# Will this change to a Trainium2 kernel pass its check?

The kernel runs 3 model parts in a row (ditxl, bertb, codegen350) on the 8 cores of one Trainium2 chip. It is written with Tile and Bass and kept as a source tree under src/, which a build step joins into one file. The check builds it, runs it in the instruction-level simulator with the race detector on, and compares the outputs with a reference. The source before the change passes.

## The change

~~~diff
--- a/src/codegen350/ff.py
+++ b/src/codegen350/ff.py
@@ -2,27 +2,32 @@
 from src.common.kernel import ACT
 from src.codegen350 import config as c
 HID, SHARE, SUM = 3, (4, 5), 6
-def up(k):
-    t, s, pe, act = k.t, k.s, k.pe, k.act
+def up(k, first, last_chunk):
+    t, s, pe = k.t, k.s, k.pe
     ps = k.bank(HID)[:, : 4 * c.B].rearrange("p (m b) -> p m b", m=4)
-    for m in range(4):
+    if first == 0:
+        pe.wait_ge(s.late_f, 32)
+    for m in range(first, last_chunk):
         for j in range(c.KC):
             last = pe.matmul(ps[:, m, :], t.c_wup[:, j, 128 * m : 128 * m + 128], t.c_hT[:, j, :], start=j == 0, stop=j == c.KC - 1)
-    last.then_inc(s.cf_pe, 1)
-    act.wait_ge(s.cf_pe, 1)
+    if last_chunk == 4:
+        last.then_inc(s.cf_pe, 1)
 def gelu(k):
     t, s = k.t, k.s
     ps = k.bank(HID)[:, : 4 * c.B].rearrange("p (m b) -> p m b", m=4)
+    k.act.wait_ge(s.cf_pe, 1)
     for m in range(4):
         k.act.activation(t.c_hid[:, m, :], ps[:, m, :], ACT.Gelu_apprx_tanh, bias=t.b_cols[:, 62 + m : 63 + m]).then_inc(s.cf_act, 1)
-def share(k):
-    t, s, pe, act, dve = k.t, k.s, k.pe, k.act, k.dve
+def share_start(k):
+    t, s, pe = k.t, k.s, k.pe
     pe.wait_ge(s.cl_dve, 13)
     for a in range(2):
         o, at = k.bank(SHARE[a])[: c.B, :], slice(512 * a, 512 * a + 512)
         pe.matmul(o, t.c_fr[:], t.c_bdn[:, at], start=True, stop=False, skip_group_check=True)
         for i in range(4):
             pe.matmul(o[:, 128 * i : 128 * i + 128], t.c_xm[:, (4 * a + i) % c.XC, :], t.ident[:], start=False, stop=False, skip_group_check=True)
+def share(k):
+    t, s, pe, act, dve = k.t, k.s, k.pe, k.act, k.dve
     for a in range(2):
         o, at = k.bank(SHARE[a])[: c.B, :], slice(512 * a, 512 * a + 512)
         for m in range(4):
--- a/src/codegen350/load.py
+++ b/src/codegen350/load.py
@@ -9,7 +9,7 @@
     return tile[:], src.rearrange("b h (p two) e -> (h p) b (two e)", two=2)
 def keys(k, i):
     issue(k, c.KEYS[i], [piece(k, "k_past", i, (k.t.c_k0, k.t.c_k1, k.t.c_k2, k.t.c_k3)[i])])
-COUNTS = {"late_f": 32, "late_v": 96}
+COUNTS = {"late_v": 96}
 def qkv(k):
     for i, n in enumerate("qkv"):
         k.sp.dma_start(k.t.c_wqkv[:, i], k.ins["codegen350_w_" + n].rearrange("(k p) n -> p k n", p=128)).then_inc(k.s.late_q, 16)
--- a/src/ditxl/down.py
+++ b/src/ditxl/down.py
@@ -3,7 +3,7 @@
 from src.common.stream import RING
 from src.ditxl import config as c
 BANKS = ((0, 4, 5), (1, 2, 3))
-SUM_BANKS = ((6, 7, 6), (1, 2, 3))
+SUM_BANKS = ((6, 7, 6), (1, 2, 1))
 def down(k, u, first, last_chunk):
     t, s, pe, dve = k.t, k.s, k.pe, k.dve
     if first == 0:
@@ -39,10 +39,10 @@
     pe.wait_ge(getattr(s, f"x_ff_{u}{p}"), exchange.RECV)
     if u == 0:
         pe.wait_ge(s.up_act, 5)
-        if p == 2:
-            pe.wait_ge(s.rd_dve, 4)
     else:
         pe.wait_ge(s.dn_dve, 18)
+    if p == 2:
+        pe.wait_ge(s.rd_dve, 10 * u + 4)
     for r in range(8):
         mm = pe.matmul(ps, t.ident[:], (t.d_pr0, t.d_pr1)[u][:, r, f, :], start=r == 0, stop=r == 7)
     mm.then_inc(s.rd_pe, 1)
--- a/src/plan.py
+++ b/src/plan.py
@@ -41,10 +41,10 @@
 assert received_end <= EARLY_AT + 2 * 6912 and k0_end <= MIDDLE_AT and weights_end <= k0_at and over_wo_end <= ff_at and k1_end <= ff_at + 10368
 assert c_acts_end <= k2_at and acts_end <= FIRST_AT, (c_acts_end - k2_at, acts_end - FIRST_AT)
 assert FREE >= 0, FREE
-LOADED = {"late_f": {"c_wup", "c_wdn"}, "late_v": {"c_v0", "c_v1", "c_v2", "c_v3", "c_wo"}}
-LATE = LOADED["late_f"] | LOADED["late_v"]
-NEW = {"c_nmax", "c_mrow", "c_ps", "c_dd", "c_u", "c_mix", "c_hid", "c_part", "b_out"}
+LOADED = {"late_v": {"c_v0", "c_v1", "c_v2", "c_v3", "c_wo"}}
+LATE = LOADED["late_v"]
+NEW = {"c_nmax", "c_mrow", "c_ps", "c_dd", "c_u", "c_mix", "c_part", "b_out"}
 SUM = {"c_part", "c_pr", "c_blk", "c_y", "ident"}
 FIRST = {n for n, *_ in PLAN} - LATE - NEW - SUM | {"ident"}
-SECOND = NEW | LATE | {"c_sb", "c_nm", "c_p", "c_xm", "c_z", "c_v", "c_hT", "c_hrow", "c_fr", "c_bdn", "ones", "ident", "b_cols", "b_y"}
+SECOND = NEW | LATE | {"c_sb", "c_nm", "c_p", "c_xm", "c_z", "c_v", "c_hid", "c_wdn", "c_hrow", "c_fr", "c_bdn", "ones", "ident", "b_y"}
 
--- a/src/schedule.py
+++ b/src/schedule.py
@@ -85,21 +85,27 @@
     k.pe.wait_ge(k.s.bd_act, 5)
     k.pe.wait_ge(k.s.ro_act, 1)
     keys.turns(k, 6, (6, 7, 0))
+    k.pe.wait_ge(k.s.ro_act, 2)
+    keys.turns(k, 9, (4,))
+    k.pe.wait_ge(k.s.cr_dve, rot.COLUMNS)
+    keys.turns(k, 10, (5,))
     keys.turned(k, k.pe, 9)
+    keys.turns(k, 11, (6,))
+    keys.turned(k, k.pe, 12)
     down.residual(k, 1)
 def codegen350(k):
     cqkv.ln_start(k)
     down.down(k, 1, 7, 9)
     cqkv.ln_end(k)
-    k.pe.wait_ge(k.s.cl_act, 2)
+    k.pe.wait_ge(k.s.cr_dve, rot.ROT)
     k.pe.wait_ge(k.s.dn_dve, 18)
-    keys.turns(k, 9, (6, 7, 3))
-    k.pe.wait_ge(k.s.cr_dve, rot.ROT)
-    k.pe.wait_ge(k.s.ro_act, 2)
     cqkv.products(k)
-    keys.turned(k, k.pe, 12)
+    k.act.preload_act_table(ACT.Gelu_apprx_tanh)
+    cff.up(k, 0, 2)
+    scores.scores(k)
+    cff.up(k, 2, 4), cff.gelu(k)
+    k.act.preload_act_table_set("natural_log_exp_and_others")
     k.pe.wait_ge(k.s.cq_dve, 4)
-    scores.scores(k)
     for p in range(3):
         down.total(k, 1, p)
     out.rows(k, 1)
@@ -107,11 +113,10 @@
     scores.maximum(k)
     k.pe.wait_ge(k.s.ro_act, 4)
     bout.rows(k)
-    cff.up(k)
     scores.exps(k)
+    cff.share_start(k)
     k.pe.wait_ge(k.s.br_act, 1)
     scores.values(k)
-    cff.gelu(k)
     cff.share(k)
 def program(k):
     tc, nc, s, t = k.tc, k.nc, k.s, k.t
~~~

## Review

The change reorders the codegen350 phase and alters release sets in src/plan.py and the total banks in src/ditxl/down.py. What does src/schedule.py hold around these regions?

~~~text
$ cat -n src/schedule.py | sed -n '1,80p'
1	from concourse import mybir
2	from src.bertb import ff, qkv as bqkv
3	from src.bertb import heads as bheads
4	from src.bertb import oproj as boproj
5	from src.bertb import out as bout
6	from src.codegen350 import ff as cff
7	from src.codegen350 import keys, rot, scores
8	from src.codegen350 import qkv as cqkv
9	from src import stream_order as stream
10	from src.codegen350.load import COUNTS
11	from src.plan import FIRST, LOADED, SECOND, SUM
12	from src.common import exchange, setup
13	from src.common.warm import warm
14	from src.ditxl import columns, down, heads, ln1, load, mod, oproj, out, own, qkv, up
15	BF, ACT = mybir.dt.bfloat16, mybir.ActivationFunctionType
16	def first_vectors(k):
17	    mod.silu(k)
18	    load.short_rows(k)
19	    columns.first_biases(k, 6)
20	    mod.first(k, 7)
21	    load.late_rows(k)
22	def start(k):
23	    k.act.preload_act_table_set("exp_and_others")
24	    setup.constants(k)
25	    load.early(k)
26	    qkv.fixed(k)
27	    mod.cond(k, 7)
28	    k.act.preload_act_table_set("natural_log_exp_and_others")
29	    ln1.ln1(k, lambda: first_vectors(k), lambda: mod.first_total(k, 7))
30	    mod.apply_first(k)
31	def ditxl(k):
32	    heads.run(k)
33	    oproj.send_mix(k)
34	    mod.second_total(k, 4)
35	    own.own_rows(k, 4)
36	    bqkv.columns(k, 4)
37	    oproj.project(k, 0), oproj.ln2_start(k, 0), oproj.ln2_end(k, 0), oproj.send_h2(k, 0)
38	    oproj.project(k, 1)
39	    up.up(k, 0)
40	    oproj.ln2_start(k, 1)
41	    up.up(k, 1)
42	    oproj.ln2_end(k, 1), oproj.send_h2(k, 1)
43	    k.act.preload_act_table(ACT.Gelu_apprx_tanh)
44	    up.up(k, 2)
45	    bqkv.fixed(k)
46	    down.residual(k, 0)
47	    down.down(k, 0, 0, 6)
48	    down.down(k, 0, 6, 9)
49	    down.total(k, 0, 0), bqkv.hand_over(k, 0)
50	    down.total(k, 0, 1), bqkv.hand_over(k, 1)
51	    for m in range(3):
52	        up.late(k, m, m + 1), up.gelu(k, 1, m, m + 1)
53	    k.act.preload_act_table_set("natural_log_exp_and_others")
54	def bertb(k):
55	    bqkv.products(k), bqkv.empty(k)
56	    bheads.run(k, lambda: (down.total(k, 0, 2), boproj.residual(k)))
57	    boproj.send_mix(k, 8)
58	    up.late(k, 3, 1)
59	    k.pe.wait_ge(k.s.at_mix, 8)
60	    keys.turns(k, 0, (0, 4, 5))
61	    keys.turned(k, k.pe, 3)
62	    boproj.project(k)
63	    up.late(k, 4, 2)
64	    boproj.ln_start(k)
65	    k.pe.wait_ge(k.s.up_act, 8)
66	    keys.turns(k, 3, (3,))
67	    boproj.ln_end(k)
68	    k.act.preload_act_table(ACT.Gelu_apprx_tanh)
69	    up.gelu(k, 1, 3, 1), up.gelu(k, 1, 4, 2)
70	    keys.turned(k, k.pe, 4)
71	    ff.up(k), ff.residual(k)
72	    k.act.preload_act_table_set("natural_log_exp_and_others")
73	    keys.turns(k, 4, (6, 7))
74	    ff.down(k)
75	    rot.ranks(k), rot.masks(k)
76	    keys.turned(k, k.pe, 6)
77	    ff.ln_start(k)
78	    down.down(k, 1, 0, 2)
79	    ff.ln_end(k)
80	    cqkv.hand_over(k)
~~~

In what order do the codegen350 and program functions in the second half of src/schedule.py issue their parts?

~~~text
$ cat -n src/schedule.py | sed -n '81,160p'
81	    k.pool.wait_ge(k.s.x_hand_c, exchange.RECV)
82	    out.rows(k, 0)
83	    down.down(k, 1, 2, 7)
84	    rot.rotation(k, 5)
85	    k.pe.wait_ge(k.s.bd_act, 5)
86	    k.pe.wait_ge(k.s.ro_act, 1)
87	    keys.turns(k, 6, (6, 7, 0))
88	    keys.turned(k, k.pe, 9)
89	    down.residual(k, 1)
90	def codegen350(k):
91	    cqkv.ln_start(k)
92	    down.down(k, 1, 7, 9)
93	    cqkv.ln_end(k)
94	    k.pe.wait_ge(k.s.cl_act, 2)
95	    k.pe.wait_ge(k.s.dn_dve, 18)
96	    keys.turns(k, 9, (6, 7, 3))
97	    k.pe.wait_ge(k.s.cr_dve, rot.ROT)
98	    k.pe.wait_ge(k.s.ro_act, 2)
99	    cqkv.products(k)
100	    keys.turned(k, k.pe, 12)
101	    k.pe.wait_ge(k.s.cq_dve, 4)
102	    scores.scores(k)
103	    for p in range(3):
104	        down.total(k, 1, p)
105	    out.rows(k, 1)
106	def codegen350_end(k):
107	    scores.maximum(k)
108	    k.pe.wait_ge(k.s.ro_act, 4)
109	    bout.rows(k)
110	    cff.up(k)
111	    scores.exps(k)
112	    k.pe.wait_ge(k.s.br_act, 1)
113	    scores.values(k)
114	    cff.gelu(k)
115	    cff.share(k)
116	def program(k):
117	    tc, nc, s, t = k.tc, k.nc, k.s, k.t
118	    k.y0, k.y1 = nc.dram_tensor("y0_rows", [768, 1152], BF), nc.dram_tensor("y1_rows", [384, 768], BF)
119	    def store(*pairs):
120	        for arm in tc.SwitchCoreId([mybir.EngineType.SP], n=128):
121	            if arm.logical % 8 == 0:
122	                for out, src in pairs:
123	                    nc.sync.dma_start(out, src)
124	    used = lambda names: [v[:] for n, v in vars(t).items() if n in names]
125	    first = {(s.enda, 1): used(FIRST) + [k.psum[:]], (s.got0, 1): [k.y0[:, :]]}
126	    for n, tensors in LOADED.items():
127	        first[getattr(s, n), COUNTS[n]] = used(tensors)
128	    with tc.tile_critical(name="layers", done=first):
129	        stream.stream(k)
130	        start(k)
131	        ditxl(k)
132	        bertb(k)
133	        codegen350(k)
134	        k.dve.wait_ge(s.ro_act, 4)
135	        k.dve.wait_ge(s.ck_act, 6)
136	        k.dve.memset(t.c_nm[:], 0.0).then_inc(s.enda, 1)
137	        exchange.wait_rank0(k.sp, [s.x_y0_0, s.x_y0_1], 2, s.sent0, s.own0)
138	        k.sp.nop().then_inc(s.got0, 1)
139	    store((k.outs[0][:, :], k.y0[:, :]))
140	    with tc.tile_critical(name="codegen350", done={(s.end, 1): used(SECOND) + [k.psum[:]], (s.got1, 1): [k.y1[:, :]]}):
141	        codegen350_end(k)
142	        k.dve.memset(t.c_nm[:], 0.0).then_inc(s.end, 1)
143	        exchange.wait_rank0(k.sp, [s.x_y1_0], 1, s.sent1, s.own1)
144	        k.sp.nop().then_inc(s.got1, 1)
145	    with tc.tile_critical(name="sum", done={(s.end2, 1): used(SUM) + [k.psum[:]]}):
146	        cff.finish(k)
147	        k.sp.wait_ge(s.x_out, exchange.RECV)
148	        k.sp.nop().then_inc(s.end2, 1)
149	        k.pool.wait_ge(s.sent, 10 * exchange.SENT)
150	        k.pool.wait_ge(s.sent_h2, 6 * exchange.SENT)
151	        k.pool.wait_ge(s.sent_ff, 6 * exchange.SENT)
152	    store((k.outs[2].rearrange("t (r f) -> t r f", r=8), t.c_y[:]), (k.outs[1][:, :], k.y1[:, :]))
~~~

The first block is closed on PSUM and FIRST, and c_hid, c_wup and c_wdn move into FIRST by the changed sets. Which banks, tiles and counts do the turns of src/codegen350/keys.py use?

~~~text
$ cat -n src/codegen350/keys.py | sed -n '1,60p'
1	from src.common.kernel import BF
2	from src.common.stream import RING
3	from src.codegen350 import config as c
4	GROUPS = c.B // c.GROUP
5	def tile(k, b):
6	    t = k.t
7	    return (t.c_k0, t.c_k1, t.c_k2, t.c_k3)[b // c.PIECE], b % c.PIECE
8	def key_t(k, b):
9	    v, i = tile(k, b)
10	    return v[:, i, :]
11	ORDER = (6, 7, 8, 9, 10, 11, 0, 1, 2, 3, 4, 5)
12	def turn(k, r, bank):
13	    s, pe, engine = k.s, k.pe, (k.act, k.dve)[r % 2]
14	    first = c.GROUP * ORDER[r]
15	    v, i = tile(k, first)
16	    if i == 0:
17	        n = c.KEYS[first // c.PIECE]
18	        pe.wait_ge(k.ring[n % RING], 16 * (n // RING + 1))
19	    ps = k.bank(bank, dt=BF)
20	    for b in range(c.GROUP):
21	        last = pe.transpose(ps[:, 128 * b : 128 * b + 128], v[:, i + b, :], k.t.ident[:])
22	    last.then_inc(s.ck_pe, 1)
23	    engine.wait_ge(s.ck_pe, r + 1)
24	    out, src = v[:, i : i + c.GROUP, :], ps.rearrange("p (b n) -> p b n", n=128)
25	    if engine is k.act:
26	        engine.copy(out, src).then_inc(s.ck_act, 1)
27	    else:
28	        engine.tensor_copy(out, src).then_inc(s.ck_dve, 1)
29	def turns(k, first, banks):
30	    for i, bank in enumerate(banks):
31	        turn(k, first + i, bank)
32	def turned(k, engine, n):
33	    engine.wait_ge(k.s.ck_act, (n + 1) // 2)
34	    engine.wait_ge(k.s.ck_dve, n // 2)
~~~

In the query and product part, which banks and semaphores do ln_start, ln_end and products use, and on which engines?

~~~text
$ cat -n src/codegen350/qkv.py | sed -n '1,80p'
1	from src.common import exchange
2	from src.common.kernel import ALU
3	from src.common.norm_t import Norm, affine, center, mean_pe, scaled, variance
4	from src.codegen350 import config as c
5	BANKS = {"q": 0, "k": 4, "v": 5, "qr": 1, "kr": 2}
6	STATS = (6, 7)
7	def hand_over(k):
8	    k.pool.wait_ge(k.s.bd_dve, 11)
9	    exchange.gather(k, k.t.c_ya[:], k.t.b_y[:], k.s.x_hand_c, "R p k l -> S p R k l")
10	def ln(k):
11	    t, s = k.t, k.s
12	    base = {"pe": 0, "dve": 1, "act": -1}
13	    return Norm(t.c_x[:], t.c_x[:], t.c_c[:], t.c_sq[:], t.c_rstd[:], t.c_t[:], t.eps5[:], c.D, STATS, (s.cl_pe, s.cl_dve, s.cl_act), base, c.SUMS)
14	def ln_start(k):
15	    t, s, m = k.t, k.s, ln(k)
16	    k.dve.wait_ge(s.x_hand_c, exchange.RECV)
17	    for i in range(2):
18	        k.dve.tensor_copy(t.c_x[:, :, 48 * i : 48 * i + 48], t.c_ya[:, 6 + i, :, :]).then_inc(s.cl_dve, 1)
19	    k.pe.wait_ge(s.cl_dve, 2)
20	    mean_pe(k, m, 1), center(k, m, 1)
21	def ln_end(k):
22	    t, s, m = k.t, k.s, ln(k)
23	    variance(k, m, 1), scaled(k, m, 1)
24	    affine(k, m, 1, t.c_hT[:], t.b_cols[:, 46:54], t.b_cols[:, 54:62], [j % c.XC for j in range(c.KC)])
25	    k.dve.tensor_scalar(t.c_xm[:], t.c_x[:], t.c_first[:], None, ALU.mult).then_inc(s.cl_dve, 1)
26	def products(k):
27	    t, s, pe, dve, act = k.t, k.s, k.pe, k.dve, k.act
28	    for i, n in enumerate("qkv"):
29	        ps = k.bank(BANKS[n])[:, : c.B]
30	        if i == 0:
31	            pe.wait_ge(s.late_q, 48)
32	        for j in range(c.KC):
33	            if i == 0:
34	                pe.wait_ge(s.cl_dve, 5 + j)
35	            last = pe.matmul(ps, t.c_wqkv[:, i, j, :], t.c_hT[:, j, :], start=j == 0, stop=j == c.KC - 1)
36	        last.then_inc(s.cq_pe, 1)
37	    act.wait_ge(s.cq_pe, 3)
38	    for h in range(2):
39	        act.copy(t.c_v[:, h, :], k.bank(BANKS["v"])[64 * h : 64 * h + 64, : c.B]).then_inc(s.cq_act, 1)
40	    qr = k.bank(BANKS["qr"])[:, : 4 * c.B].rearrange("p (i b) -> p i b", i=4)
41	    kr = k.bank(BANKS["kr"])[:, : 2 * c.B].rearrange("p (h b) -> p h b", h=2)
42	    dve.wait_ge(s.cq_pe, 1)
43	    dve.tensor_copy(t.c_q[:], k.bank(BANKS["q"])[:, : c.B]).then_inc(s.cq_dve, 1)
44	    pe.wait_ge(s.cq_dve, 1)
45	    for i in range(4):
46	        last = pe.matmul(qr[:, i, :], t.c_rot4[:, i, :], t.c_q[:], start=True, stop=True)
47	    last.then_inc(s.cq_pe, 1)
48	    dve.wait_ge(s.cq_pe, 2)
49	    dve.tensor_copy(t.c_k[:], k.bank(BANKS["k"])[:, : c.B]).then_inc(s.cq_dve, 1)
50	    dve.wait_ge(s.cq_pe, 4)
51	    dve.tensor_copy(t.c_qbd[:], qr).then_inc(s.cq_dve, 1)
52	    pe.wait_ge(s.cq_dve, 2)
53	    for h in range(2):
54	        last = pe.matmul(kr[:, h, :], t.c_rot4[:, 2 * h, :], t.c_k[:], start=True, stop=True)
55	    last.then_inc(s.cq_pe, 1)
56	    dve.wait_ge(s.cq_pe, 5)
57	    dve.wait_ge(s.cq_dve, 3)
58	    own = t.c_qbd[:64].rearrange("p (h r) b -> p h r b", h=2)[:, :, 0, :]
59	    dve.tensor_mul(t.c_z[:], own, kr[:64]).then_inc(s.cq_dve, 1)
~~~

The changed up now writes PSUM before and after scores. Which banks do scores, maximum, exps and values use, and what do they wait for?

~~~text
$ cat -n src/codegen350/scores.py | sed -n '1,80p'
1	from src.common.kernel import ACT, ALU, AX, BF
2	from src.codegen350 import config as c
3	from src.codegen350.keys import key_t
4	S, TURN, SELF, ROW, SP, DEN, OUT = 0, 4, 5, 6, 7, 1, 2
5	def four(k, bank):
6	    return k.bank(bank)[:, : 4 * c.B].rearrange("p (i b) -> p i b", i=4)
7	def scores(k):
8	    t, s, pe, dve = k.t, k.s, k.pe, k.dve
9	    ps = four(k, S)
10	    pe.wait_ge(s.cq_dve, 3)
11	    for b in range(c.B):
12	        last = pe.matmul(ps[:, :, b], key_t(k, b), t.c_qbd[:, :, b], start=b == 0, stop=False, skip_group_check=True)
13	    last.then_inc(s.cs_pe, 1)
14	    dve.wait_ge(s.cs_pe, 1)
15	    for h in range(2):
16	        at = slice(64 * h, 64 * h + 64)
17	        dve.tensor_copy(t.c_sb[at], ps[at, 2 * h : 2 * h + 2, :]).then_inc(s.cs_dve, 1)
18	def maximum(k):
19	    t, s, pe, dve = k.t, k.s, k.pe, k.dve
20	    tp = k.bank(TURN, dt=BF)[: c.B, :256].rearrange("b (r n) -> b r n", r=2)
21	    own = k.bank(SELF)[: c.B, :2]
22	    pe.wait_ge(s.cs_dve, 2)
23	    pe.wait_ge(s.cq_dve, 4)
24	    pe.wait_ge(s.cq_act, 2)
25	    for r in range(2):
26	        pe.transpose(tp[:, r, :], t.c_sb[:, r, :], t.ident[:])
27	    for h in range(2):
28	        last = pe.matmul(own[:, h : h + 1], t.c_z[:, h, :], t.ones[:64, 0:1], start=True, stop=True)
29	    last.then_inc(s.cs_pe, 1)
30	    dve.wait_ge(s.cs_pe, 2)
31	    dve.reduce_max(t.c_nm[:], tp.rearrange("b r (h n) -> b h r n", h=2), axis=AX.XY, negate=True).then_inc(s.cs_dve, 1)
32	    dve.wait_ge(s.cs_dve, 3)
33	    dve.scalar_tensor_tensor(t.c_nmax[:], own, -1.0, t.c_nm[:], ALU.mult, ALU.min).then_inc(s.cs_dve, 1)
34	    row = k.bank(ROW)[0:1, : 2 * c.B].rearrange("p (h b) -> p h b", h=2)
35	    pe.wait_ge(s.cs_dve, 4)
36	    for h in range(2):
37	        last = pe.matmul(row[:, h, :], t.c_nmax[:, h : h + 1], t.ident[: c.B, : c.B], start=True, stop=True)
38	    last.then_inc(s.cs_pe, 1)
39	    dve.wait_ge(s.cs_pe, 3)
40	    dve.tensor_copy(t.c_mrow[:], row).then_inc(s.cs_dve, 1)
41	def exps(k):
42	    t, s, pe, act = k.t, k.s, k.pe, k.act
43	    ps, sp = four(k, S), k.bank(SP)[:, : 2 * c.B]
44	    flat = lambda v: v.rearrange("p h b -> p (h b)")
45	    pe.wait_ge(s.cs_dve, 5)
46	    for h in range(2):
47	        pe.matmul(ps, t.c_hrow[:, h, :], t.c_mrow[:, h : h + 1, :].to_broadcast([1, 4, c.B]), start=False, stop=h == 1, skip_group_check=True)
48	    pe.matmul(sp, t.ones[:64, :], flat(t.c_z[:]), start=True, stop=False)
49	    pe.matmul(sp, t.ones[0:1, :], flat(t.c_mrow[:]), start=False, stop=True).then_inc(s.cs_pe, 1)
50	    act.wait_ge(s.cs_pe, 4)
51	    for h in range(2):
52	        at = slice(64 * h, 64 * h + 64)
53	        act.activation(t.c_p[at, 2 * h : 2 * h + 2, :], ps[at, 2 * h : 2 * h + 2, :], ACT.Exp, scale=c.SCALE).then_inc(s.cs_act, 1)
54	    act.activation(flat(t.c_ps[:]), sp, ACT.Exp, scale=c.SCALE).then_inc(s.cs_act, 1)
55	def values(k):
56	    t, s, pe, act, dve = k.t, k.s, k.pe, k.act, k.dve
57	    den = k.bank(DEN)[:, : 2 * c.B].rearrange("p (h b) -> p h b", h=2)
58	    out = four(k, OUT)
59	    by_head = lambda v: v.rearrange("p (h r) b -> p h r b", h=2)
60	    pe.wait_ge(s.cs_act, 2)
61	    for r in range(2):
62	        last = pe.matmul(den, t.ones[:], by_head(t.c_p[:])[:, :, r, :], start=r == 0, stop=r == 1)
63	    last.then_inc(s.cs_pe, 1)
64	    for b in range(c.B):
65	        v = (t.c_v0, t.c_v1, t.c_v2, t.c_v3)[b // c.PIECE][:, b % c.PIECE, :]
66	        last = pe.matmul(out[:, :, b], v, t.c_p[:, :, b], start=True, stop=True)
67	    last.then_inc(s.cs_pe, 1)
68	    dve.wait_ge(s.cs_act, 3)
69	    dve.wait_ge(s.cs_pe, 5)
70	    dve.tensor_add(t.c_dd[:], den, t.c_ps[:]).then_inc(s.cs_dve, 1)
71	    act.wait_ge(s.cs_dve, 6)
72	    act.activation(t.c_dd[:], t.c_dd[:], ACT.Ln).then_inc(s.cs_act, 1)
73	    act.wait_ge(s.cs_act, 4)
74	    act.activation(t.c_dd[:], t.c_dd[:], ACT.Exp, scale=-1.0).then_inc(s.cs_act, 1)
75	    dve.wait_ge(s.cq_act, 2)
76	    dve.tensor_mul(t.c_u[:], t.c_ps[:64], t.c_v[:]).then_inc(s.cs_dve, 1)
77	    o = by_head(out)
78	    dve.wait_ge(s.cs_pe, 6)
79	    dve.wait_ge(s.cs_dve, 7)
80	    dve.tensor_add(t.c_u[:], t.c_u[:], o[:64, :, 0, :]).then_inc(s.cs_dve, 1)
~~~

The semaphores ro_act and cr_dve now gate turns 9 and 10. What increments does src/codegen350/rot.py make, and what are COLUMNS and ROT?

~~~text
$ cat -n src/codegen350/rot.py | sed -n '1,80p'
1	from src.common.kernel import ALU
2	from src.codegen350 import config as c
3	def ranks(k):
4	    t, s, dve = k.t, k.s, k.dve
5	    for arm in dve.switch_core_id(n=128):
6	        one = 1.0 if arm.logical % 8 == 0 else 0.0
7	        dve.memset(t.c_first[:], one).then_inc(s.cr_dve, 1)
8	        dve.memset(t.c_fr[:], one).then_inc(s.cr_dve, 1)
9	def masks(k):
10	    t, s, dve = k.t, k.s, k.dve
11	    for out, value in (
12	        (t.c_rot4[:], 0.0), (t.c_row[:, 0, :], 1.0), (t.c_row[:, 1, :], 0.0), (t.c_one[:], 1.0), (t.c_hrow[:, 0, 0:64], 1.0), (t.c_hrow[:, 1, 64:128], 1.0),
13	        (t.c_hrow[:, 0, 64:128], 0.0), (t.c_hrow[:, 1, 0:64], 0.0), (t.c_p[:], 0.0),
14	    ):
15	        dve.memset(out, value).then_inc(s.cr_dve, 1)
16	def rotation(k, bank):
17	    t, s, dve, pe = k.t, k.s, k.dve, k.pe
18	    dve.wait_ge(s.rows_c, 48)
19	    dve.wait_ge(s.cr_dve, 11)
20	    for h in range(2):
21	        for odd in range(2):
22	            at = slice(64 * h + odd, 64 * h + 32, 2)
23	            dve.tensor_copy(t.c_row[:, 0, at], t.c_cs[:, 0, :]).then_inc(s.cr_dve, 1)
24	            dve.tensor_scalar(t.c_row[:, 1, at], t.c_cs[:, 1, :], -1.0 if odd else 1.0, None, ALU.mult).then_inc(s.cr_dve, 1)
25	    pe.wait_ge(s.cr_dve, 19)
26	    ps = k.bank(bank)[:, 0:2]
27	    for i in range(2):
28	        last = pe.matmul(ps[:, i : i + 1], t.c_row[:, i, :], t.c_one[:], start=True, stop=True)
29	    last.then_inc(s.cr_pe, 1)
30	    pairs = t.ident[:].rearrange("p (a two) -> p a two", two=2)
31	    dve.wait_ge(s.cr_pe, 1)
32	    dve.tensor_copy(t.c_csc[:], ps).then_inc(s.cr_dve, 1)
33	    dve.tensor_copy(t.c_swap[:, :, 0], pairs[:, :, 1]).then_inc(s.cr_dve, 1)
34	    dve.tensor_copy(t.c_swap[:, :, 1], pairs[:, :, 0]).then_inc(s.cr_dve, 1)
35	    dve.wait_ge(s.cr_dve, 22)
36	    dve.tensor_scalar(t.c_swap[:], t.c_swap[:], t.c_csc[:, 1:2], None, ALU.mult).then_inc(s.cr_dve, 1)
37	    dve.wait_ge(s.cr_dve, 23)
38	    swapped = t.c_swap[:].rearrange("p a two -> p (a two)")
39	    dve.scalar_tensor_tensor(t.c_rot[:], t.ident[:], t.c_csc[:, 0:1], swapped, ALU.mult, ALU.add).then_inc(s.cr_dve, 1)
40	    dve.wait_ge(s.cr_dve, 24)
41	    for i in range(4):
42	        h, r = i // 2, i % 2
43	        dve.tensor_copy(t.c_rot4[:, i, 64 * r : 64 * r + 64], t.c_rot[:, 64 * h : 64 * h + 64]).then_inc(s.cr_dve, 1)
44	COLUMNS, ROT = 20, 28
~~~

The total for unit 1, part 2 moves to bank 1. What do down, residual and total do in src/ditxl/down.py, and what counts do rd_pe and rd_dve reach?

~~~text
$ cat -n src/ditxl/down.py | sed -n '1,70p'
1	from src.common import exchange
2	from src.common.kernel import ALU
3	from src.common.stream import RING
4	from src.ditxl import config as c
5	BANKS = ((0, 4, 5), (1, 2, 3))
6	SUM_BANKS = ((6, 7, 6), (1, 2, 3))
7	def down(k, u, first, last_chunk):
8	    t, s, pe, dve = k.t, k.s, k.pe, k.dve
9	    if first == 0:
10	        if u == 0:
11	            for i in (c.WDN, c.WDN + 1):
12	                pe.wait_ge(k.ring[i % RING], 16 * (i // RING + 1))
13	            pe.wait_ge(s.op_act, 12)
14	        else:
15	            dve.wait_ge(s.sent_ff, 3 * exchange.SENT)
16	    for m in range(first, last_chunk):
17	        if m >= 3:
18	            pe.wait_ge(s.dn_dve, 9 * u + m - 2)
19	        ps = k.bank(BANKS[u][m % 3])[:, :384]
20	        for j, n in enumerate(c.CHUNKS):
21	            if m == 0:
22	                pe.wait_ge(s.up_act, 5 * u + j + 1)
23	            mm = pe.matmul(ps, t.d_wdn[:n, j, 128 * m : 128 * m + 128], t.d_hid[:n, j, :], start=j == 0, stop=j == 4)
24	        mm.then_inc(s.dn_pe, 1)
25	        dve.wait_ge(s.dn_pe, 9 * u + m + 1)
26	        dve.tensor_copy(t.d_part[:, :, m, :], ps.rearrange("p (s l) -> p s l", s=8)).then_inc(s.dn_dve, 1)
27	        if m % 3 == 2:
28	            p = m // 3
29	            k.pool.wait_ge(s.dn_dve, 9 * u + m + 1)
30	            f = slice(m - 2, m + 1)
31	            exchange.scatter(k, (t.d_pr0, t.d_pr1)[u][:, :, f, :], t.d_part[:, :, f, :], getattr(s, f"x_ff_{u}{p}"), "R p S m l -> S p R m l", s.sent_ff)
32	def residual(k, u):
33	    t, dve = k.t, k.dve
34	    dve.tensor_tensor(t.d_r[:, u], t.d_r[:, u], t.d_mbd[:].unsqueeze(2).to_broadcast([128, c.KC, c.L]), ALU.add).then_inc(k.s.rd_dve, 1)
35	def total(k, u, p):
36	    t, s, pe, dve = k.t, k.s, k.pe, k.dve
37	    ps = k.bank(SUM_BANKS[u][p])[:, : 3 * c.L]
38	    f = slice(3 * p, 3 * p + 3)
39	    pe.wait_ge(getattr(s, f"x_ff_{u}{p}"), exchange.RECV)
40	    if u == 0:
41	        pe.wait_ge(s.up_act, 5)
42	        if p == 2:
43	            pe.wait_ge(s.rd_dve, 4)
44	    else:
45	        pe.wait_ge(s.dn_dve, 18)
46	    for r in range(8):
47	        mm = pe.matmul(ps, t.ident[:], (t.d_pr0, t.d_pr1)[u][:, r, f, :], start=r == 0, stop=r == 7)
48	    mm.then_inc(s.rd_pe, 1)
49	    dve.wait_ge(s.rd_pe, 3 * u + p + 1)
50	    if p == 0:
51	        dve.wait_ge(s.rd_dve, 10 * u + 1)
52	    for m in range(3):
53	        j = 3 * p + m
54	        dve.scalar_tensor_tensor(t.d_y[:, u, j, :], ps[:, c.L * m : c.L * m + c.L], t.d_mod[:, 3, j : j + 1], t.d_r[:, u, j, :], ALU.mult, ALU.add).then_inc(s.rd_dve, 1)
~~~

rd_dve 14 must mean that the three reads of bank 1 for part 0 are over. The changed function share is split from share_start. What do the rest of share and finish in src/codegen350/ff.py read and wait for?

~~~text
$ cat -n src/codegen350/ff.py | sed -n '1,75p'
1	from src.common import exchange
2	from src.common.kernel import ACT
3	from src.codegen350 import config as c
4	HID, SHARE, SUM = 3, (4, 5), 6
5	def up(k):
6	    t, s, pe, act = k.t, k.s, k.pe, k.act
7	    ps = k.bank(HID)[:, : 4 * c.B].rearrange("p (m b) -> p m b", m=4)
8	    for m in range(4):
9	        for j in range(c.KC):
10	            last = pe.matmul(ps[:, m, :], t.c_wup[:, j, 128 * m : 128 * m + 128], t.c_hT[:, j, :], start=j == 0, stop=j == c.KC - 1)
11	    last.then_inc(s.cf_pe, 1)
12	    act.wait_ge(s.cf_pe, 1)
13	def gelu(k):
14	    t, s = k.t, k.s
15	    ps = k.bank(HID)[:, : 4 * c.B].rearrange("p (m b) -> p m b", m=4)
16	    for m in range(4):
17	        k.act.activation(t.c_hid[:, m, :], ps[:, m, :], ACT.Gelu_apprx_tanh, bias=t.b_cols[:, 62 + m : 63 + m]).then_inc(s.cf_act, 1)
18	def share(k):
19	    t, s, pe, act, dve = k.t, k.s, k.pe, k.act, k.dve
20	    pe.wait_ge(s.cl_dve, 13)
21	    for a in range(2):
22	        o, at = k.bank(SHARE[a])[: c.B, :], slice(512 * a, 512 * a + 512)
23	        pe.matmul(o, t.c_fr[:], t.c_bdn[:, at], start=True, stop=False, skip_group_check=True)
24	        for i in range(4):
25	            pe.matmul(o[:, 128 * i : 128 * i + 128], t.c_xm[:, (4 * a + i) % c.XC, :], t.ident[:], start=False, stop=False, skip_group_check=True)
26	    for a in range(2):
27	        o, at = k.bank(SHARE[a])[: c.B, :], slice(512 * a, 512 * a + 512)
28	        for m in range(4):
29	            if a == 0:
30	                pe.wait_ge(s.cf_act, m + 1)
31	            pe.matmul(o, t.c_hid[:, m, :], t.c_wdn[:, m, at], start=False, stop=False, skip_group_check=True)
32	    pe.wait_ge(s.cs_dve, 10)
33	    for a in range(2):
34	        o, at = k.bank(SHARE[a])[: c.B, :], slice(512 * a, 512 * a + 512)
35	        for h in range(2):
36	            last = pe.matmul(o, t.c_mix[:, h, :], t.c_wo[:, h, at], start=False, stop=h == 1, skip_group_check=True)
37	        last.then_inc(s.cf_pe, 1)
38	    act.wait_ge(s.cf_pe, 2)
39	    act.copy(t.c_part[:, :512], k.bank(SHARE[0])[: c.B, :]).then_inc(s.cf_act, 1)
40	    dve.wait_ge(s.cf_pe, 3)
41	    dve.tensor_copy(t.c_part[:, 512:], k.bank(SHARE[1])[: c.B, :]).then_inc(s.cf_dve, 1)
42	def finish(k):
43	    t, s, pe, dve, pool = k.t, k.s, k.pe, k.dve, k.pool
44	    pool.wait_ge(s.cf_act, 5)
45	    pool.wait_ge(s.cf_dve, 1)
46	    exchange.scatter(k, t.c_pr[:], t.c_part[:], s.x_part, "R t (S f) -> S t R f")
47	    ps = k.bank(SUM)[: c.B, :128]
48	    pe.wait_ge(s.x_part, exchange.RECV)
49	    for r in range(8):
50	        last = pe.matmul(ps, t.ident[: c.B, : c.B], t.c_pr[:, r, :], start=r == 0, stop=r == 7)
51	    last.then_inc(s.cf_pe, 1)
52	    dve.wait_ge(s.cf_pe, 4)
53	    dve.tensor_copy(t.c_blk[:], ps).then_inc(s.cf_dve, 1)
54	    pool.wait_ge(s.cf_dve, 2)
55	    exchange.gather(k, t.c_y[:], t.c_blk[:], s.x_out, "R t f -> S t R f")
~~~

src/codegen350/ff.py shows up writing bank 3 and share writing banks 4 and 5, and cl_dve 13 gates share. A turn that opens a key tile waits for the load of that tile. In what order does src/stream_order.py queue them?

~~~text
$ cat -n src/stream_order.py | sed -n '1,80p'
1	from src.bertb import load as b
2	from src.codegen350 import load as g
3	from src.common.exchange import RECV
4	from src.ditxl import load as d
5	def stream(k):
6	    s, wait = k.s, k.sp.wait_ge
7	    d.first(k)
8	    d.rows(k)
9	    d.second(k)
10	    b.rows(k)
11	    b.first(k)
12	    g.rows(k)
13	    g.keys(k, 2)
14	    wait(s.x_mix0, RECV)
15	    b.up(k, 0)
16	    wait(s.at_pv, 2)
17	    wait(s.x_h2_02, RECV)
18	    b.up(k, 1)
19	    wait(s.x_hand1, RECV)
20	    wait(s.op_pe, 10)
21	    b.up(k, 2), b.up(k, 3), g.keys(k, 3), b.down(k, 0), g.keys(k, 0)
22	    wait(s.x_bmix, RECV)
23	    b.down(k, 1), b.down(k, 2)
24	    wait(s.rd_pe, 3)
25	    b.down(k, 3)
26	    wait(s.bo_pe, 3)
27	    g.qkv(k)
28	    wait(s.up_pe, 10)
29	    g.keys(k, 1)
30	    wait(s.bu_pe, 3)
31	    g.ff(k)
32	    wait(s.x_hand_c, RECV)
33	    wait(s.bd_pe, 2)
34	    for i in range(4):
35	        g.values(k, i)
36	    g.out(k)
37	    wait(s.late_v, 96)
~~~

The diff changes COUNTS in src/codegen350/load.py, and late_f 32 must mean that both loads ended. Which transfers raise late_f and late_v?

~~~text
$ cat -n src/codegen350/load.py | sed -n '1,60p'
1	from src.common.stream import issue
2	from src.codegen350 import config as c
3	def rows(k):
4	    t, sp, g = k.t, k.sp, lambda n: k.ins["codegen350_" + n]
5	    for dst, src in ((t.c_cs[:, 0, :], g("cos")[:, :]), (t.c_cs[:, 1, :], g("sin")[:, :]), (t.c_bdn[:], g("b_down").rearrange("(a d) -> a d", a=1))):
6	        sp.dma_start(dst, src).then_inc(k.s.rows_c, 16)
7	def piece(k, name, i, tile):
8	    src = k.ins["codegen350_" + name][c.PIECE * i : c.PIECE * (i + 1)]
9	    return tile[:], src.rearrange("b h (p two) e -> (h p) b (two e)", two=2)
10	def keys(k, i):
11	    issue(k, c.KEYS[i], [piece(k, "k_past", i, (k.t.c_k0, k.t.c_k1, k.t.c_k2, k.t.c_k3)[i])])
12	COUNTS = {"late_f": 32, "late_v": 96}
13	def qkv(k):
14	    for i, n in enumerate("qkv"):
15	        k.sp.dma_start(k.t.c_wqkv[:, i], k.ins["codegen350_w_" + n].rearrange("(k p) n -> p k n", p=128)).then_inc(k.s.late_q, 16)
16	def ff(k):
17	    for n in ("up", "down"):
18	        dst = k.t.c_wup if n == "up" else k.t.c_wdn
19	        k.sp.dma_start(dst[:], k.ins["codegen350_w_" + n].rearrange("(k p) n -> p k n", p=128)).then_inc(k.s.late_f, 16)
20	def values(k, i):
21	    k.sp.dma_start(*piece(k, "v_past", i, (k.t.c_v0, k.t.c_v1, k.t.c_v2, k.t.c_v3)[i])).then_inc(k.s.late_v, 16)
22	def out(k):
23	    src = k.ins["codegen350_w_o"].rearrange("(h e) n -> e h n", h=2)
24	    for i in range(2):
25	        k.sp.dma_start(k.t.c_wo[64 * i : 64 * i + 64], src).then_inc(k.s.late_v, 16)
~~~

Turn 9, on bank 4, now waits for ro_act 2 before the norm. Which banks does out.rows in src/ditxl/out.py use for each unit, and who raises ro_act?

~~~text
$ cat -n src/ditxl/out.py | sed -n '1,50p'
1	from src.common import exchange
2	from src.common.kernel import BF
3	from src.ditxl import config as c
4	BANKS = ((0, 4), (1, 2))
5	def rows(k, u):
6	    t, s, pe, act = k.t, k.s, k.pe, k.act
7	    pe.wait_ge(s.rd_dve, 10 * u + 10)
8	    for i, (b, f0, n) in enumerate(((BANKS[u][0], 0, 5), (BANKS[u][1], 5, 4))):
9	        ps = k.bank(b, dt=BF)[: c.L, :]
10	        for f in range(n):
11	            last = pe.transpose(ps[:, 128 * f : 128 * f + 128], t.d_y[:, u, f0 + f, :], t.ident[:])
12	        last.then_inc(s.ro_pe, 1)
13	        act.wait_ge(s.ro_pe, 2 * u + i + 1)
14	        act.copy(t.d_out[:, u, 128 * f0 : 128 * (f0 + n)], ps[:, : 128 * n]).then_inc(s.ro_act, 1)
15	    h = c.HALVES[u]
16	    k.pool.wait_ge(s.ro_act, 2 * u + 2)
17	    exchange.to_rank0(k, lambda r: k.y0[384 * h + c.L * r : 384 * h + c.L * (r + 1), :], t.d_out[:, u, :], (s.x_y0_0, s.x_y0_1)[u], s.sent0, s.own0)
~~~

out.rows uses 0, 4 and 1, 2. The wait for cl_act 2 is dropped before products. Which engines read the statistics banks 6 and 7 in the norm, and does cl_dve cover them?

~~~text
$ cat -n src/common/norm_t.py | sed -n '1,80p'
1	from src.common.kernel import ACT, ALU
2	class Norm:
3	    def __init__(self, r, rb, c, sq, rstd, t, eps, width, banks, sems, base, sums=None):
4	        self.r, self.rb, self.c, self.sq, self.rstd, self.t, self.eps, self.width = r, rb, c, sq, rstd, t, eps, width
5	        self.banks, self.pe, self.dve, self.act, self.base = banks, *sems, base
6	        self.chunks, self.tokens = r.shape[1], r.shape[2]
7	        self.sums = list(range(self.chunks)) if sums is None else sums
8	def copies(k, m, groups):
9	    n = m.chunks // groups
10	    for g in range(groups):
11	        k.act.wait_ge(m.dve, m.base["dve"] + g + 1)
12	        k.act.copy(m.rb[:, n * g : n * g + n, :], m.r[:, n * g : n * g + n, :]).then_inc(m.act, 1)
13	def mean_pe(k, m, groups):
14	    n = m.chunks // groups
15	    ps = k.bank(m.banks[0])[:, : m.tokens]
16	    for i, j in enumerate(m.sums):
17	        if i < m.chunks and i % n == 0:
18	            k.pe.wait_ge(m.act, m.base["act"] + i // n + 1)
19	        last = k.pe.matmul(ps, k.t.ones[:], m.rb[:, j, :], start=i == 0, stop=i == len(m.sums) - 1)
20	    last.then_inc(m.pe, 1)
21	def center(k, m, groups):
22	    shape = [128, m.chunks, m.tokens]
23	    ps = k.bank(m.banks[0])[:, : m.tokens].unsqueeze(1).to_broadcast(shape)
24	    k.dve.wait_ge(m.pe, m.base["pe"] + 1)
25	    k.dve.wait_ge(m.dve, m.base["dve"] + groups)
26	    k.dve.scalar_tensor_tensor(m.c, ps, 1.0 / m.width, m.r, ALU.mult, ALU.subtract, reverse1=True).then_inc(m.dve, 1)
27	    k.act.wait_ge(m.dve, m.base["dve"] + groups + 1)
28	    k.act.activation(m.sq, m.c, ACT.Square, scale=float(m.width) ** -0.5).then_inc(m.act, 1)
29	def variance(k, m, groups):
30	    ps = k.bank(m.banks[1])[:, : m.tokens]
31	    k.pe.wait_ge(m.act, m.base["act"] + groups + 1)
32	    for i, j in enumerate(m.sums):
33	        last = k.pe.matmul(ps, k.t.ones[:], m.sq[:, j, :], start=i == 0, stop=i == len(m.sums) - 1)
34	    last.then_inc(m.pe, 1)
35	    k.act.wait_ge(m.pe, m.base["pe"] + 2)
36	    k.act.activation(m.rstd, ps, ACT.Ln, bias=m.eps).then_inc(m.act, 1)
37	    k.act.wait_ge(m.act, m.base["act"] + groups + 2)
38	    k.act.activation(m.rstd, m.rstd, ACT.Exp, scale=-0.5).then_inc(m.act, 1)
39	def scaled(k, m, groups):
40	    k.dve.wait_ge(m.act, m.base["act"] + groups + 3)
41	    k.dve.tensor_mul(m.t, m.c, m.rstd.unsqueeze(1).to_broadcast([128, m.chunks, m.tokens])).then_inc(m.dve, 1)
42	def affine(k, m, groups, out, gain, bias, of=None):
43	    k.dve.wait_ge(m.dve, m.base["dve"] + groups + 2)
44	    for j in range(out.shape[1]):
45	        i = j if of is None else of[j]
46	        k.dve.tensor_scalar(out[:, j, :], m.t[:, i, :], gain[:, j : j + 1], bias[:, j : j + 1], ALU.mult, ALU.add).then_inc(m.dve, 1)
~~~

Does the changed kernel pass the check?

## Verdict

1. The change moves turns 9 to 11 to banks 4, 5, 6 before the norm, codegen up and gelu into the first block, share_start ahead of values, and total 1/2 from bank 3 to bank 1.
2. Turns: bank 4 waits ro_act 2 (out.py 14), bank 5 waits cr_dve 20 = 2 + 9 + 8 + 1, the copy at rot.py 32, and bank 6 follows turned 9. turned 12 precedes mean_pe and products.
3. Dropping cl_act 2 is safe: c_hT follows scaled, which waits for the Exp after the read of bank 7.
4. Bank 3: dn_dve 18 precedes up, and total no longer writes it. Bank 1: rd_dve 14 = 1 + 9 + 1 + 3 proves part 0 read; cq_dve 4 covers c_qbd and c_z.
5. c_wup and c_wdn: PE waits late_f 32, and the loads wait only for earlier work (bu_pe 3). For c_hid, enda follows ro_act 4, after gelu on ACT.
6. share_start: banks 4 and 5 were read before cs_dve 4, and exps waits cs_dve 5; values uses 1 and 2.
7. The heaviest risk is reuse of bank 1, closed by rd_dve 14.

Forecast: passes.

## The check

~~~text
tile_stack_ditxl_bertb_codegen350.py: 43 modules, 1822 lines
Relative error of output 0 in the simulator: 2.491e-03
Relative error of output 1 in the simulator: 5.698e-03
Relative error of output 2 in the simulator: 7.306e-03
1 passed
~~~

## What the pass rests on

The check printed 1 passed with errors up to 7.306e-03, so the question of the verdict is answered: the changed kernel passes. The pass does not show why. Does it rest on the wait for rd_dve 14 in src/ditxl/down.py, now that total 1/2 writes bank 1 like total 1/0?

In total of src/ditxl/down.py the changed SUM_BANKS puts parts 0 and 2 of unit 1 both on bank 1. DVE reads part 0 there in three scalar_tensor_tensor instructions, which raise rd_dve to 14. PE waits for that count before the matmuls of part 2. Without the wait, PE has just x_ff_12 and dn_dve 18 ahead of it, and neither follows those reads, so the matmuls of part 2 can overwrite bank 1 while DVE still reads it. The kernel should fail with a data race on PSUM bank 1.

~~~diff
--- a/src/ditxl/down.py
+++ b/src/ditxl/down.py
@@ -41,7 +41,7 @@
         pe.wait_ge(s.up_act, 5)
     else:
         pe.wait_ge(s.dn_dve, 18)
-    if p == 2:
+    if p == 2 and u == 0:
         pe.wait_ge(s.rd_dve, 10 * u + 4)
     for r in range(8):
         mm = pe.matmul(ps, t.ident[:], (t.d_pr0, t.d_pr1)[u][:, r, f, :], start=r == 0, stop=r == 7)
~~~

PSUM bank conflict: a worker should raise PsumBankConflict on PSUM bank 1, between a PE matmul of total 1/2 and a DVE scalar_tensor_tensor of total 1/0.

~~~text
tile_stack_ditxl_bertb_codegen350.py: 43 modules, 1822 lines
E   concourse.bass_interp.WorkerRaceCondition: Worker process crashed during simulation: 4 (exit code 1), 5 (exit code 1), 6 (exit code 1)
E   Worker 4 raised bass_rust.PsumBankConflict: PSUM bank conflict (core 3): PE WRITE(banks) and the earlier DVE READ(banks) both use PSUM bank 1, partitions 0-31, and nothing orders them: the earlier instruction is DVE instruction #248 and engine PE is only synchronized with DVE instructions through #243. Two engines may not access one 2048-byte PSUM bank within the same 32-partition quadrant at the same time, reads included and whether or not their bytes overlap (here partitions 0-127 on DVE and 0-127 on PE): the bank is one single-ported RAM per partition and the hardware does not arbitrate. On trn2 the NEFF runs to completion and NRT reports TRAINIUM_NC_ERROR_TYPE_PSUM_COLLISION (NRT_EXEC_COMPLETED_WITH_ERR, code 1004), a colliding read can return corrupted data and a colliding Activation or DVE write is mostly dropped; measured for every pairing of a PE write, an Activation read or write and a DVE read or write in one block, clean across quadrants and across banks. Order the two with a semaphore wait, or put them on different banks. (neuron-cc's scheduler fences such pairs, in a
E   Prior Instruction I-4731 : DVE TensorScalarPtr out=[dt.bfloat16@timed_kernel/d_y_195_set+528:[[864, 128], [1, 48]]] in=[dt.float32@banks_set+608:[[4096, 128], [1, 48]], dt.float32@timed_kernel/d_mod_115_set+29:[[36, 128], [1, 1]], dt.float32@timed_kernel/d_r_194_set+528:[[864, 128], [1, 48]]] op0=AluOpType.mult reverse0=False op1=AluOpType.add reverse1=False apply_transpose=False is_tensor_scalar_addr=False is_scalar_tensor_tensor=True is_tensor_tensor_scan=False negate_second_output=False  update:S[rd_dve]++1 layer=timed_kernel
E   Current Instruction I-4748 :  PE Matmult wait:S[dn_dve]>=18 out=[dt.float32@banks_set+512:[[4096, 128], [1, 144]]] in=[dt.bfloat16@timed_kernel/d_pr1_158_set+288:[[3456, 128], [1, 144]], dt.bfloat16@timed_kernel/ident_94_set:[[128, 128], [1, 128]]] start_tensor_calc=True stop_tensor_calc=False tile_size=(128, 128) tile_position=(0, 0)  layer=timed_kernel
E   Prior READ AP: PhysicalAccessPattern(ap=[[4096, 128], [1, 48]], offset=608, dtype=dt.float32, dynamic_ap_info=None, memref='banks', memsetref='banks_set', shape_register=None, bass_ap=None)
E   Current WRITE AP: PhysicalAccessPattern(ap=[[4096, 128], [1, 144]], offset=512, dtype=dt.float32, dynamic_ap_info=None, memref='banks', memsetref='banks_set', shape_register=None, bass_ap=None)
E   Prior Instruction Traceback:
E     File "test_sim_stack_ditxl_bertb_codegen350.py", line 1161, in test_tile_stack_ditxl_bertb_codegen350
E       _rtest()
E     File "test_sim_stack_ditxl_bertb_codegen350.py", line 867, in test_tile_stack_ditxl_bertb_codegen350
E       _ret = tile_stack_ditxl_bertb_codegen350_kernel(tc, ins, outs)
E     File "src/main.py:27, in tile_stack_ditxl_bertb_codegen350_kernel
E       schedule__program(k)
E     File "src/schedule.py:138, in schedule__program
E       schedule__codegen350(k)
E     File "src/schedule.py:110, in schedule__codegen350
E       ditxl_down__total(k, 1, p)
E     File "src/ditxl/down.py:54, in ditxl_down__total
E       dve.scalar_tensor_tensor(t.d_y[:, u, j, :], ps[:, ditxl_config__L * m : ditxl_config__L * m + ditxl_config__L], t.d_mod[:, 3, j : j + 1], t.d_r[:, u, j, :], common_kernel__ALU.mult, common_kernel__ALU.add).then_inc(s.rd_dve, 1)
E   Current Instruction Traceback:
E     File "test_sim_stack_ditxl_bertb_codegen350.py", line 1161, in test_tile_stack_ditxl_bertb_codegen350
E       _rtest()
E     File "test_sim_stack_ditxl_bertb_codegen350.py", line 867, in test_tile_stack_ditxl_bertb_codegen350
E       _ret = tile_stack_ditxl_bertb_codegen350_kernel(tc, ins, outs)
E     File "src/main.py:27, in tile_stack_ditxl_bertb_codegen350_kernel
E       schedule__program(k)
E     File "src/schedule.py:138, in schedule__program
E       schedule__codegen350(k)
E     File "src/schedule.py:110, in schedule__codegen350
E       ditxl_down__total(k, 1, p)
E     File "src/ditxl/down.py:47, in ditxl_down__total
E       mm = pe.matmul(ps, t.ident[:], (t.d_pr0, t.d_pr1)[u][:, r, f, :], start=r == 0, stop=r == 7)
E   (The other workers' errors are in this exception's `raised`, and on stderr.)
1 failed
~~~

## Why

In src/ditxl/down.py the change puts parts 0 and 2 of unit 1 both on bank 1. The PE wait for rd_dve 14 holds the matmuls of part 2 behind the DVE reads of part 0: ten increments come from unit 0, one from residual of unit 1 and three from those reads. With it the check passed. With the wait kept for unit 0 alone, worker 4 raised PsumBankConflict on bank 1, between the scalar_tensor_tensor of line 54 and the matmul of line 47. The runs do not isolate the other orders, such as late_f 32, ro_act 2 or cr_dve 20.

In these versions, two totals of one unit sharing a bank held with an rd_dve wait between them, unit 1 on three separate banks held without one, and unit 1 sharing bank 1 without it failed.

Read before the verdict: src/schedule.py:1-80, src/schedule.py:81-160, src/codegen350/keys.py:1-60, src/codegen350/qkv.py:1-80, src/codegen350/scores.py:1-80, src/codegen350/rot.py:1-80, src/ditxl/down.py:1-70, src/codegen350/ff.py:1-75, src/stream_order.py:1-80, src/codegen350/load.py:1-60, src/ditxl/out.py:1-50, src/common/norm_t.py:1-80.
